# Will this change to a Trainium2 kernel pass its check?

The kernel runs 3 model parts in a row (dino, conformer, roberta) on the 8 cores of one Trainium2 chip. It is written with Tile and Bass and kept as a source tree under src/, which a build step joins into one file. The check builds it, runs it in the instruction-level simulator with the race detector on, and compares the outputs with a reference. The source before the change passes.

## The change

~~~diff
--- a/src/roberta/ffn.py
+++ b/src/roberta/ffn.py
@@ -16,14 +16,15 @@
         k, w = self.k, self.k.w[self.layer, "w_up"]
         w_of = lambda kk, j: w(kk, P * chunks[j], P)
         return Columns(self.nc, dst, per, w_of, lambda kk: k.y_T[:, kk, half(X)], KD)
-    def up_first(self, X):
+    def up_first(self, X, part):
         k = self.k
-        self._begin()
-        for b in range(4):
-            self.ps["up", X, b] = k.bank([P, 4, P])
-        dst = [self.ps["up", X, c // 4][:, c % 4, :] for c in range(KF)]
-        self.hidden = self._hidden(X, dst, range(KF), 4)
-        k.last_pe = self.hidden.by_k(*range(4))
+        if not part:
+            self._begin()
+            for b in range(4):
+                self.ps["up", X, b] = k.bank([P, 4, P])
+            dst = [self.ps["up", X, c // 4][:, c % 4, :] for c in range(KF)]
+            self.hidden = self._hidden(X, dst, range(KF), 4)
+        k.last_pe = self.hidden.by_k(2 * part, 2 * part + 1)
     def up_second(self, X, b):
         self.k.last_pe = self.hidden.rest(range(4, KD), range(4 * b, 4 * b + 4))
     def gelu_four(self, X, b, i):
--- a/src/roberta/guard.py
+++ b/src/roberta/guard.py
@@ -55,33 +55,37 @@
         order = k.banks.free
         k.banks.free = order[::-1]
         with tc.If(self.flag[X] > 0):
-            heads = k.areas["acts"].tile([P, KF, T], BF16, "hT")
-            keys, queries = (heads[0:DH, H * i : H * (i + 1), :] for i in range(2))
-            for what, to, tokens in ((KEYS, keys, slice(0, T)), (QUERIES, queries, half(X))):
-                for par in range(2):
-                    rows = self.sources[what][DH * par : DH * (par + 1), :, tokens]
-                    nc.vector.tensor_copy(to[:, par::2, tokens], rows)
-            s, turned, out = k.bank([P, T]), k.bank([P, KO, P], BF16), k.bank([P, DH])
+            sums, turned = k.bank([P, 512]), k.bank([P, KO, P], BF16)
+            s, out = sums[:, 0:T], sums[:, T : T + DH]
             tile = lambda name, *shape: k.areas["small"].tile([P, *shape], BF16, f"x_{name}", bufs=1)[:]
-            prob, probT, mix = tile("prob", T), tile("probT", 2, P), tile("mix", H, DH)
-            with tc.For_i(0, H) as h:
-                of_head = lambda x: x[:, bass.ds(h, 1), :].rearrange("p o t -> p (o t)")
-                nc.tensor.matmul(s[:], of_head(queries)[:, half(X)], of_head(keys), start=True, stop=True)
-                soft = RowSoftmax(nc, k.areas["small"], s[:], scale=SCALE)
-                soft.find_max()
-                soft.exp(prob)
-                turn_tiles(nc, lambda kc: turned[:, kc, :], lambda kc: prob[:, half(kc)], k.consts.ident[:], range(2))
-                nc.vector.tensor_copy(probT, turned[:, 0:2, :])
-                v_of = lambda kc: v[:, kc, bass.ds(h, 1), 0:DH].rearrange("p o e -> p (o e)")
-                accumulate(nc, out[:], lambda kc: probT[:, kc, :], v_of, range(2))
-                soft.invert()
-                nc.vector.tensor_scalar_mul(of_head(mix), out[:], soft.inverse[:])
+            prob, probT, mix, queries = tile("prob", T), tile("probT", 2, P), tile("mix", H, DH), tile("queries", H, P)
+            self._by_head(queries[0:DH], QUERIES, slice(0, 4), half(X))
+            for g in range(2):
+                keys = k.areas["z"].tile([P, 4 * T], BF16, "x_keys", tag="z")[0:DH].rearrange("p (h t) -> p h t", t=T)
+                self._by_head(keys, KEYS, slice(2 * g, 2 * g + 2), slice(0, T))
+                with tc.For_i(0, 4) as i:
+                    of_head = lambda x, h: x[:, bass.ds(h, 1), :].rearrange("p o t -> p (o t)")
+                    h = i + 4 * g
+                    nc.tensor.matmul(s, of_head(queries[0:DH], h), of_head(keys, i), start=True, stop=True)
+                    soft = RowSoftmax(nc, k.areas["small"], s, scale=SCALE)
+                    soft.find_max()
+                    soft.exp(prob)
+                    turn_tiles(nc, lambda kc: turned[:, kc, :], lambda kc: prob[:, half(kc)], k.consts.ident[:], range(2))
+                    nc.vector.tensor_copy(probT, turned[:, 0:2, :])
+                    v_of = lambda kc: of_head(v[:, kc, :, 0:DH], h)
+                    accumulate(nc, out, lambda kc: probT[:, kc, :], v_of, range(2))
+                    soft.invert()
+                    nc.vector.tensor_scalar_mul(of_head(mix, h), out, soft.inverse[:])
             rows = mix.rearrange("p h e -> p (h e)")
             chunk = lambda c: rows[:, P * c : P * (c + 1)]
             turn_tiles(nc, lambda c: turned[:, c, :], chunk, k.consts.ident[:], range(KO))
             for c in range(KO):
                 add_bias(nc, mixT[:, c, :], turned[:, c, :], bias_of(c), False)
-            for t in (s, turned, out):
+            for t in (sums, turned):
                 k.release(t)
         k.banks.free = order
+    def _by_head(self, to, what, chunks, tokens):
+        for par in range(2):
+            rows = self.sources[what][DH * par : DH * (par + 1), chunks, tokens]
+            self.nc.vector.tensor_copy(to[:, par::2, :], rows)
 
--- a/src/roberta/plan.py
+++ b/src/roberta/plan.py
@@ -8,7 +8,7 @@
     Area("x_in", 4),
     Area("keep", 49),
     Area("raw", 8),
-    Area("small", 11, whole=True, bufs=2),
+    Area("small", 13, whole=True, bufs=2),
     Area("acts", 12),
     Area("probs", 4, bufs=2),
     Area("z", 4, bufs=2),
--- a/src/roberta/stages.py
+++ b/src/roberta/stages.py
@@ -11,7 +11,7 @@
     PVA0 DA0 STB0 PB0 z1 flA PVA1 DA1 xTA0 xcA0@a STB1 PB1 z1 flB xTA1 xcA1 z1 exA OA10 OA11 uA1@a OA0 OA1 uA0@a
     RB1 RB0 PVB0 DB0 PVB1 DB1 z1 xTB0 xcB0@a z1 xTB1 xcB1@a z1 exB aA1
     norm_columns OB10 OB11 gelu uB1@a OB0 OB1 uB0@a aA0 w16@v gA nA0 z3@A1 z3@A0 tA0 nA1 tA1 eA4@a tA2 eA0 eA6
-    eA1 eA7 eA2 eA3 upA eA5@a yA0 yA1 yA2 geA4 geA5 geA6 geA0 geA1 geA7 yA3 geA12 geA8 geA9 geA2 geA3 geA13
+    eA1 eA7 eA2 eA3 upA0 upA1 eA5@a yA0 yA1 yA2 geA4 geA5 geA6 geA0 geA1 geA7 yA3 geA12 geA8 geA9 geA2 geA3 geA13
     geA10 geA14 geA15 geA11
 """
 ATTENTION = """
@@ -19,9 +19,9 @@
     KA3 ftB2 frB@p feB5@a KeA1@a feB0 feB1 VB0 feB2 feB3 feB6 feB7 KB2 KB3 VeA KB0 KB1 QeA1 KeB1 KeA0@a KeB0@a
     VB1 skA sqA nkA nqA VB2 skB nkB fiA STA0 gaA deA PA0 STA1 PA1 VB3 VeB RA0 RA1
     PVA0 DA0 QB0 flA PVA1 DA1 QB1 QeB0@a xTA0 xcA0@a QB2 xTA1 xcA1 QB3 QeB1@a exA OA0 sqB OA1 uA0@a nqB OA10 fiB gaB OA11 deB
-    uA1 STB0 PB0 STB1 PB1 RB1 RB0 PVB0 DB0 z1 flB PVB1 DB1 aA0 {after_A} xTB0 xcB0@a z1 xTB1 xcB1@a z1 exB aA1 gA@p
-    OB10 OB11 gelu uB1@a OB0 OB1 nA0 nA1 tA0 tA1 tA2 eA0 uB0 eA1 eA6 eA2 eA7 eA4@a eA5@a eA3 upA
-    yA0 geA0 geA1 geA2 geA3 yA1 geA4 yA2 geA8 geA9 geA5 geA10 yA3 geA11 geA6 geA7 geA12 geA13 geA14 geA15
+    uA1 STB0 PB0 STB1 PB1 RB1 RB0 PVB0 z1 flB PVB1 z1 aA0 {after_A} aA1 gA@p DB0 nA0 nA1 tA0 eA0 eA1 xTB0 xcB0@a tA1
+    eA4@a eA5@a tA2 eA6 eA7 eA2 eA3 upA0 DB1 xTB1 xcB1@a gelu upA1 exB OB10 OB11 uB1@a OB0 OB1 uB0 yA0 geA0 geA1 geA2 geA3
+    yA1 geA4 yA2 geA8 geA9 geA5 geA10 yA3 geA11 geA6 geA7 geA12 geA13 geA14 geA15
 """
 def ffn(k, steps, layer, store):
     if layer == 0:
--- a/src/roberta/steps.py
+++ b/src/roberta/steps.py
@@ -73,7 +73,7 @@
             "R": lambda: att.o_residual(X, n),
             "O": lambda: att.o_mm(X, n // 10, n % 10),
             "u": lambda: att.o_send(X, n, on_act),
-            "up": lambda: ffn.up_first(X),
+            "up": lambda: ffn.up_first(X, n),
             "y": lambda: ffn.up_second(X, n),
             "ge": lambda: ffn.gelu_four(X, *divmod(n, 4)),
             "dn": lambda: ffn.down_mm(X, n // 10, range(4 * (n % 10), 4 * (n % 10) + 4)),
~~~

## Review

The diff changes the guard branch, the area plan, two stage orders and up_first. The guard hunk moves keys from area acts to area z and drops one bank. Starting from src/roberta/plan.py in the diff: how large is each area?

~~~text
$ cat -n src/roberta/plan.py | sed -n '1,70p'
1	from src.common.arena import Area
2	from src.common.names import BF16, F32, P
3	from src.common.program import Layer
4	from src.common.stream import weight
5	from src.common.vectors import ColumnBlocks, PoolVectors
6	from src.roberta.config import D, H, KD, NL, T, VP
7	AREAS = (
8	    Area("x_in", 4),
9	    Area("keep", 49),
10	    Area("raw", 8),
11	    Area("small", 11, whole=True, bufs=2),
12	    Area("acts", 12),
13	    Area("probs", 4, bufs=2),
14	    Area("z", 4, bufs=2),
15	    Area("zn", 4, bufs=2),
16	    Area("residuals", 6, bufs=3),
17	)
18	WEIGHTS = {
19	    "w_k": (2, 16, True), "w_q": (2, 16, True), "w_v": (2, 4, True),
20	    "w_o": (1, 4, False), "w_up": (1, 32, False), "w_down": (1, 4, False),
21	}
22	VECTOR_BLOCKS = ((("b_q", "b_k", "b_v", "b_up"), P), (("g_a", "b_a"), P), (("g_m", "b_m"), 2 * P))
23	PLACES = ((64, 0), (96, 32))
24	class Roberta(Layer):
25	    def __init__(self, prog, ins, out):
26	        super().__init__(prog, "roberta", AREAS, ins, out)
27	        self.x_in = self.areas["x_in"].tile([P, 2, D], BF16, "x_in")
28	        self.u, self.res, self.fin, self.x_ps, self.rows, self.counted = {}, {}, {}, {}, {}, {}
29	        self.last_pe = self.last_sum = None
30	        self.plan_loads()
31	    def plan_loads(self):
32	        self.w = {}
33	        for layer in range(NL):
34	            for name, (per, reads, packed) in WEIGHTS.items():
35	                if name == "w_down" and layer == NL - 1:
36	                    reads += 1
37	                self.w[layer, name] = weight(f"{name}{layer}", self.ins[name][layer, :, :], per, packed, reads)
38	        self.vec = ColumnBlocks(self.nc, self.ins, *VECTOR_BLOCKS)
39	        vectors = [load.on(self.nc.scalar) for load in self.vec.loads(self.areas["small"])]
40	        self.stream.plan(*vectors, *self.w.values())
41	    def place(self):
42	        keep = self.areas["keep"]
43	        self.x_T, self.y_T = (keep.tile([P, KD, T], BF16, n) for n in ("x_T", "y_T"))
44	        self.v_tiles = [keep.tile([P, 2, H, VP], BF16, f"v{i}") for i in range(2)]
45	        self.recv = [keep.tile([P, D], BF16, f"recv{i}") for i in range(4)]
46	        for X in range(2):
47	            self.u[0, X] = self.u[1, X] = keep.tile([P, D], BF16, f"u{X}")
48	    def bias(self, name, layer, c, n=1):
49	        return self.vec(name, layer * self.vec.block_of(name).count(name) // NL + c, n)
50	    def affine(self, site, layer, kk):
51	        return tuple(self.vec(name, layer * KD + kk) for name in (("g_a", "b_a"), ("g_m", "b_m"))[site])
52	    def load_rows(self):
53	        ins, raw = self.ins, PoolVectors(self.nc, self.areas["raw"], 4, D)
54	        self.raw = raw
55	        raw.load(0, 3, ins["b_o"][0:1, :])
56	        for names, places in zip((("g_a", "b_a"), ("g_m", "b_m")), PLACES):
57	            for name, p in zip(names, places):
58	                raw.load(p, 0, ins[name][:, :])
59	        self.bo_row = self.areas["z"].tile([P, D], BF16, "bo_row", tag="z")
60	        raw.spread(self.bo_row[:], 0, 3)
61	        raw.load(PLACES[0][1], 0, ins["b_down"][:, :], add=True)
62	        raw.load(PLACES[1][1], 0, ins["b_o"][1:NL, :], add=True)
63	    def spread_rows(self):
64	        for layer in range(NL):
65	            for site in range(2):
66	                tiles = [self.areas["keep"].tile([P, D], BF16, f"row_{what}{site}{layer}") for what in "gs"]
67	                for t, p in zip(tiles, PLACES[site]):
68	                    self.raw.spread(t[:], p, layer)
69	                self.rows[site, layer] = tiles
70	        self.areas["raw"].end()
~~~

Lines 7-17 of src/roberta/plan.py give the sizes: small 11 with whole=True and bufs=2, acts 12, z 4 with bufs=2, still without units. Line 1 imports Area from src/common/arena.py. What is the unit in that file, and what does a tag mean for slots?

~~~text
$ cat -n src/common/arena.py | sed -n '1,80p'
1	from concourse.tile import free_sbuf_bytes_per_partition
2	from src.common.names import BANK, BANKS, F32, bytes_of
3	GRAIN = 32
4	class Space:
5	    def __init__(self, size):
6	        self.free = [(0, size)]
7	    def take(self, n, high=False):
8	        gaps = reversed(self.free) if high else self.free
9	        gap = next((g for g in gaps if g[1] - g[0] >= n), None)
10	        if gap is None:
11	            return None
12	        first, end = gap
13	        at = end - n if high else first
14	        i = self.free.index(gap)
15	        self.free[i : i + 1] = [g for g in ((first, at), (at + n, end)) if g[0] < g[1]]
16	        return at
17	    def give(self, at, n):
18	        self.free = sorted([*self.free, (at, at + n)])
19	        joined = []
20	        for first, end in self.free:
21	            if joined and joined[-1][1] == first:
22	                joined[-1] = (joined[-1][0], end)
23	            else:
24	                joined.append((first, end))
25	        self.free = joined
26	class Memory:
27	    def __init__(self, pool, size, grain):
28	        self.pool, self.grain, self.space = pool, grain, Space(size)
29	        self.taken = {}
30	        self.tags = 0
31	    def grains(self, n):
32	        return -(-n // self.grain) * self.grain
33	    def take(self, n, who, high=False):
34	        n = self.grains(n)
35	        at = self.space.take(n, high)
36	        if at is None:
37	            raise MemoryError(f"{who} wants {n} bytes; free: {self.space.free}; taken:\n{self.map()}")
38	        self.taken[at] = n, who
39	        return at
40	    def give(self, at):
41	        n, _ = self.taken.pop(at)
42	        self.space.give(at, n)
43	    def map(self):
44	        return "\n".join(f"  {at:6d} {n:6d} {who}" for at, (n, who) in sorted(self.taken.items()))
45	    def place(self, at, shape, dtype, name, bufs=1, tag=None):
46	        self.tags += 1
47	        return self.pool.tile(shape, dtype, name=name, tag=tag or f"{name}.{self.tags}", bufs=bufs, offset=at)
48	class Arena:
49	    def __init__(self, tc, stack):
50	        size = free_sbuf_bytes_per_partition(tc) // GRAIN * GRAIN
51	        self.sbuf = Memory(stack.enter_context(tc.sbuf_pool(name="sbuf", bufs=1)), size, GRAIN)
52	        self.psum = Memory(stack.enter_context(tc.psum_pool(name="psum", bufs=1)), BANK * BANKS, BANK)
53	    def areas(self, layer, *areas):
54	        return {a.name: Lease(self.psum if a.banks else self.sbuf, layer, a) for a in areas}
55	class Area:
56	    def __init__(self, name, kib=0, banks=0, whole=False, bufs=1):
57	        self.name, self.banks, self.whole, self.bufs = name, banks, whole, bufs
58	        self.size = BANK * banks or 1024 * kib
59	class Ring:
60	    def __init__(self, at, size, bufs, tag):
61	        self.at, self.size, self.bufs, self.tag = at, size, bufs, tag
62	class Lease:
63	    def __init__(self, memory, layer, area):
64	        self.memory, self.area, self.name = memory, area, f"{layer} {area.name}"
65	        self.rings, self.used, self.at = {}, 0, None
66	    def tile(self, shape, dtype, name, tag=None, bufs=None):
67	        tag, bufs = tag or name, bufs or self.area.bufs
68	        if tag not in self.rings:
69	            size = self.memory.grains(bytes_of(shape, dtype))
70	            self.memory.tags += 1
71	            self.rings[tag] = Ring(self._take(size * bufs, tag), size, bufs, f"{self.name}.{tag}.{self.memory.tags}")
72	        ring = self.rings[tag]
73	        assert bytes_of(shape, dtype) <= ring.size, f"{name}: larger than the first tile of {ring.tag}"
74	        return self.memory.place(ring.at, shape, dtype, name, ring.bufs, ring.tag)
75	    def _take(self, n, tag):
76	        self.used += n
77	        if self.used > self.area.size:
78	            raise MemoryError(f"{self.name}: {self.used} bytes with {tag}, its plan says {self.area.size}")
79	        if not self.area.whole:
80	            return self.memory.take(n, f"{self.name}.{tag}")
~~~

The diff rewrites the guarded branch from line 55 of src/roberta/guard.py and takes sources, flag and banks from lines above it. What do those lines set, and in which areas?

~~~text
$ cat -n src/roberta/guard.py | sed -n '1,80p'
1	import concourse.bass as bass
2	from src.common.matmul import accumulate, add_bias, turn_tiles
3	from src.common.names import ALU, AXIS, BF16, F32, I32, P
4	from src.common.softmax import RowSoftmax
5	from src.roberta.config import DH, H, KF, KO, T, half
6	SAFE_SCORE = 60.0
7	SCALE = 0.125
8	SAFE_NORM = SAFE_SCORE / SCALE
9	KEYS, QUERIES = range(2)
10	def place(k):
11	    nc, keep = k.nc, k.areas["keep"]
12	    k.head_rows = keep.tile([P, 2], BF16, "head_rows")
13	    nc.vector.memset(k.head_rows[:], 0.0)
14	    for par in range(2):
15	        nc.vector.memset(k.head_rows[DH * par : DH * (par + 1), par : par + 1], 1.0)
16	class Guard:
17	    def __init__(self, k, qT, kT):
18	        self.k, self.nc, self.sources = k, k.nc, (kT, qT)
19	        small = lambda name, X, dtype=F32, rows=P: k.areas["small"].tile([rows, 1], dtype, f"{name}{X}")
20	        self.top, self.scale = ([small(name, X) for X in range(2)] for name in ("top", "scale"))
21	        self.too_large = [small("too_large", X, BF16) for X in range(2)]
22	        self.unsafe = [small("unsafe", X, I32, 1) for X in range(2)]
23	        self.squares, self.bank, self.flag = {}, None, {}
24	    def square(self, what, X):
25	        proof = int((what, X) == (QUERIES, 1))
26	        if proof not in self.squares:
27	            tile = self.k.areas["acts"].tile([P, KF, T], BF16, "hT")
28	            self.squares[proof] = tile[:, 0:8, :].rearrange("p (w c) t -> p w c t", w=2)
29	        x, to = self.sources[what][:, :, half(X)], self.squares[proof][:, what, :, half(X)]
30	        self.nc.vector.tensor_tensor(out=to, in0=x, in1=x, op=ALU.mult)
31	    def norms(self, what, X):
32	        if self.bank is None:
33	            self.bank, self.n = self.k.bank([P, 512]), 0
34	        squares = self.squares[int((what, X) == (QUERIES, 1))]
35	        for c in range(4):
36	            out = self.bank[:, self.n : self.n + 2]
37	            self.n += 2
38	            self.k.mm(out, squares[:, what, c, half(X)], self.k.head_rows[:], True, True)
39	    def find(self, X):
40	        self.nc.vector.reduce_max(out=self.top[X][:], in_=self.bank[:, 0 : self.n], axis=AXIS.X)
41	        others = self.top[0][:] if X else 0.0
42	        self.nc.vector.tensor_scalar(self.too_large[X][:], self.top[X][:], others, SAFE_NORM, ALU.max, ALU.is_gt)
43	    def gather(self, X):
44	        self.k.mm(self.bank[:, 64:65], self.k.consts.ones[:], self.too_large[X][:], True, True)
45	    def decide(self, X):
46	        found, tensor_scalar = self.bank[:, 64:65], self.nc.vector.tensor_scalar
47	        tensor_scalar(self.scale[X][:], found, 0.5, SCALE, ALU.is_le, ALU.mult)
48	        tensor_scalar(self.unsafe[X][:], found[0:1], 0.5, None, ALU.is_gt)
49	        self.k.release(self.bank)
50	        self.bank = None
51	    def load_flag(self, X):
52	        self.flag[X] = self.nc.values_load(self.unsafe[X][:], min_val=0, max_val=1)
53	    def exact(self, X, v, mixT, bias_of):
54	        k, nc, tc = self.k, self.nc, self.k.tc
55	        order = k.banks.free
56	        k.banks.free = order[::-1]
57	        with tc.If(self.flag[X] > 0):
58	            heads = k.areas["acts"].tile([P, KF, T], BF16, "hT")
59	            keys, queries = (heads[0:DH, H * i : H * (i + 1), :] for i in range(2))
60	            for what, to, tokens in ((KEYS, keys, slice(0, T)), (QUERIES, queries, half(X))):
61	                for par in range(2):
62	                    rows = self.sources[what][DH * par : DH * (par + 1), :, tokens]
63	                    nc.vector.tensor_copy(to[:, par::2, tokens], rows)
64	            s, turned, out = k.bank([P, T]), k.bank([P, KO, P], BF16), k.bank([P, DH])
65	            tile = lambda name, *shape: k.areas["small"].tile([P, *shape], BF16, f"x_{name}", bufs=1)[:]
66	            prob, probT, mix = tile("prob", T), tile("probT", 2, P), tile("mix", H, DH)
67	            with tc.For_i(0, H) as h:
68	                of_head = lambda x: x[:, bass.ds(h, 1), :].rearrange("p o t -> p (o t)")
69	                nc.tensor.matmul(s[:], of_head(queries)[:, half(X)], of_head(keys), start=True, stop=True)
70	                soft = RowSoftmax(nc, k.areas["small"], s[:], scale=SCALE)
71	                soft.find_max()
72	                soft.exp(prob)
73	                turn_tiles(nc, lambda kc: turned[:, kc, :], lambda kc: prob[:, half(kc)], k.consts.ident[:], range(2))
74	                nc.vector.tensor_copy(probT, turned[:, 0:2, :])
75	                v_of = lambda kc: v[:, kc, bass.ds(h, 1), 0:DH].rearrange("p o e -> p (o e)")
76	                accumulate(nc, out[:], lambda kc: probT[:, kc, :], v_of, range(2))
77	                soft.invert()
78	                nc.vector.tensor_scalar_mul(of_head(mix), out[:], soft.inverse[:])
79	            rows = mix.rearrange("p h e -> p (h e)")
80	            chunk = lambda c: rows[:, P * c : P * (c + 1)]
~~~

src/common/arena.py lines 66-78 show a ring per tag: its slot size comes from the first tile. By line 58 the area sizes are in KiB. The shown part of src/roberta/guard.py puts squares and heads in hT of acts. The new keys tile uses tag z, so which lines of src take tiles of area z?

~~~text
$ grep -rnE 'areas\[|tag="|\.end\(\)|, "hT"|\.begin\(' src
src/dino/down.py:19:    with k.areas["down"] as lease, k.areas["rows_ps"] as turned_ps:
src/dino/down.py:20:        ps = k.areas["down_ps"]
src/dino/down.py:47:        ps.end()
src/dino/down.py:51:    k.w_down.end()
src/dino/down.py:52:    k.areas["mlp"].end()
src/dino/down.py:53:    k.areas["keep"].end()
src/dino/sidejobs.py:36:        self.run(lambda: k.vec.turn(bank, k.consts.ident), lambda: k.vec.store(k.areas["keep"]))
src/dino/start.py:13:        k.areas["ln1"] as lease,
src/dino/start.py:14:        k.areas["turned_ps"] as turn_ps,
src/dino/start.py:15:        k.areas["qk_ps"] as qk_ps,
src/dino/start.py:19:        stage.begin()
src/dino/start.py:22:    k.areas["x_in"].end()
src/dino/start.py:127:        k.areas["x_in"].end(*(f"xt0_{i}" for i in range(3)), *(f"xt{c}" for c in range(1, NC)), "ln1_row")
src/dino/start.py:128:        k.raw_q.end()
src/dino/start.py:129:        k.raw_k.end()
src/dino/start.py:171:        k.raw_v.end()
src/dino/ln2.py:76:    lease = k.areas["ln2"]
src/dino/ln2.py:78:    bank = lambda i: k.areas["mlp_ps"].tile([P, 512], F32, f"b{i}")
src/dino/ln2.py:97:        w.end()
src/dino/ln2.py:117:    lease.end()
src/dino/guard.py:9:    nc, keep = k.nc, k.areas["keep"]
src/dino/plan.py:38:        x_in, ins, keep = self.areas["x_in"], self.ins, self.areas["keep"]
src/dino/plan.py:94:        keep, att = self.areas["keep"], self.areas["attention"]
src/dino/plan.py:116:        mlp = self.areas["mlp"]
src/dino/attention.py:141:    with k.areas["exps"] as lease, k.areas["attention_ps"] as ps:
src/dino/attention.py:146:        with k.areas["exact"] as exact:
src/dino/attention.py:150:    k.areas["attention"].end()
src/dino/gate_up.py:22:    act = k.areas["gates"].tile([P, 2 * TL], F32, "act")
src/dino/gate_up.py:48:    k.gate[c].end()
src/dino/gate_up.py:49:    k.up[c].end()
src/dino/gate_up.py:53:        banks = [k.areas["mlp_ps"].tile([P, 512], F32, f"b{b}") for b in (i, i + 1)]
src/dino/gate_up.py:63:        k.areas[name].end()
src/dino/gate_up.py:64:    k.areas["mlp"].end("h2all")
src/schedule.py:53:            bank = self.dino.areas["down_ps"].tile([P, 1024], BF16, "vectors", tag="down")
src/common/arena.py:98:            self.end()
src/common/stream.py:36:                load.end()
src/common/stream.py:42:            load.end()
src/roberta/stages.py:28:        k.areas["x_in"].end()
src/roberta/norm.py:10:        self.z = k.areas["z"].tile([P, D], BF16, "z")
src/roberta/norm.py:11:        self.moments = Moments(k.prog, k.areas["small"], 3, EPS)
(106 lines in all)
~~~

Lines 53-78 of src/roberta/guard.py showed the old exact branch through its loop over heads. The step tokens in src/roberta/stages.py are moved by the diff, and up_first gains n through src/roberta/steps.py, a diff file. What does each token run, and on which arguments?

~~~text
$ cat -n src/roberta/steps.py | sed -n '1,80p'
1	import re
2	from src.common.names import ACTF
3	from src.common.norm import EXP, NEWTON, POW
4	from src.common.stream import BRISK
5	from src.roberta.attention import Attention
6	from src.roberta.ffn import Ffn
7	from src.roberta.guard import KEYS, QUERIES
8	from src.roberta.norm import Norm
9	from src.roberta.start import make_columns, read_input, start_residual, turn_input
10	class Steps:
11	    def __init__(self, k, layer, prev):
12	        self.k, self.layer, self.prev = k, layer, prev
13	        self.att, self.ffn = Attention(k, layer), Ffn(k, layer)
14	        self.norms = {}
15	    def norm(self, site, X):
16	        if (site, X) not in self.norms:
17	            self.norms[site, X] = Norm(self.k, site, self.layer, X)
18	        return self.norms[site, X]
19	    def ffn_side(self):
20	        return self if self.ffn.started or self.prev is None else self.prev
21	    def __call__(self, text):
22	        for token in text.split():
23	            self.run(token)
24	    def run(self, token):
25	        k, att, ffn = self.k, self.att, self.ffn
26	        if token in ("exp", "gelu"):
27	            return k.prog.preload(ACTF.Exp if token == "exp" else ACTF.Gelu_apprx_tanh)
28	        if token == "exp_ln":
29	            return k.prog.preload_exp_ln()
30	        if token in ("columns", "norm_columns"):
31	            return make_columns(k, *((0,) if token == "columns" else (1, 2)))
32	        if weights := re.fullmatch(r"w(\d+)(@v)?", token):
33	            behind = k.last_sum if weights.group(2) else k.last_pe
34	            return k.stream.run_kib(256 * int(weights.group(1)), behind=behind, depth=BRISK)
35	        if throwaway := re.fullmatch(r"z(\d+)(?:@(f?)([AB])(\d))?", token):
36	            n, site, half_name, ch = throwaway.groups()
37	            return k.warm(int(n), k.counted[site == "f", "AB".index(half_name), int(ch)] if half_name else None)
38	        token, _, engine = token.partition("@")
39	        on_act = engine == "a"
40	        kind, half_name, index = re.fullmatch(r"([A-Za-z]+?)([AB])(\d*)", token).groups()
41	        X, n = "AB".index(half_name), int(index or 0)
42	        if kind in ("a", "g", "n", "t", "e", "r", "fa", "fg", "fn", "ft", "fe", "fr"):
43	            site = int(kind[0] == "f")
44	            owner = self.ffn_side() if site else self
45	            return self.norm_step(owner.norm(site, X), site, kind[-1], n, on_act, engine)
46	        return {
47	            "T": lambda: turn_input(k, X, n),
48	            "c": lambda: read_input(k, X, n, on_act),
49	            "k": lambda: att.qk_by_k("w_k", X, n),
50	            "q": lambda: att.qk_by_k("w_q", X, n),
51	            "rs": lambda: start_residual(k, X),
52	            "V": lambda: att.v_mm(X, (2 * n, 2 * n + 1)),
53	            "Ve": lambda: att.v_evac(X, on_act),
54	            "K": lambda: att.qk_mm("w_k", X, n),
55	            "Q": lambda: att.qk_mm("w_q", X, n),
56	            "Ke": lambda: att.qk_evac("w_k", X, n, on_act),
57	            "Qe": lambda: att.qk_evac("w_q", X, n, on_act),
58	            "sk": lambda: att.guard.square(KEYS, X),
59	            "sq": lambda: att.guard.square(QUERIES, X),
60	            "nk": lambda: att.guard.norms(KEYS, X),
61	            "nq": lambda: att.guard.norms(QUERIES, X),
62	            "fi": lambda: att.guard.find(X),
63	            "ga": lambda: att.guard.gather(X),
64	            "de": lambda: att.guard.decide(X),
65	            "fl": lambda: att.guard.load_flag(X),
66	            "ex": lambda: att.exact(X),
67	            "ST": lambda: att.probs_mm(X, n),
68	            "P": lambda: att.probs_exp(X, n),
69	            "PV": lambda: att.values(X, n),
70	            "D": lambda: att.divide(X, n),
71	            "xT": lambda: att.mix_T(X, n),
72	            "xc": lambda: att.mix_T_evac(X, n, on_act),
73	            "R": lambda: att.o_residual(X, n),
74	            "O": lambda: att.o_mm(X, n // 10, n % 10),
75	            "u": lambda: att.o_send(X, n, on_act),
76	            "up": lambda: ffn.up_first(X),
77	            "y": lambda: ffn.up_second(X, n),
78	            "ge": lambda: ffn.gelu_four(X, *divmod(n, 4)),
79	            "dn": lambda: ffn.down_mm(X, n // 10, range(4 * (n % 10), 4 * (n % 10) + 4)),
80	            "DN": lambda: ffn.down_both(X, range(4 * n, 4 * n + 4)),
~~~

The order of steps decides which tiles are live when exact takes z slots; the diff shows only some lines of src/roberta/stages.py. What are the complete orders before the change, and how do after_A and the layers connect?

~~~text
$ cat -n src/roberta/stages.py | sed -n '1,80p'
1	from src.common.arena import BankQueue
2	from src.common.home import HOME_SENT
3	from src.common.names import ALU
4	from src.roberta.config import NL
5	from src.roberta.steps import Steps
6	from src.roberta.traffic import open_block
7	FIRST = """
8	    TA0 cA0@a kA0 TA1 cA1@a qA0 kA1 TA2 cA2@a qA1 kA2 TA3 cA3@a columns qA2 kA3 qA3 KeA0@a KeA1@a QeA0 QeA1
9	    VA0 VA1 TB0 cB0 TB1 cB1@a TB2 cB2 TB3 cB3@a skA VA2 VA3 VeA@a rsA kB0 kB1 kB2 kB3 nkA KeB0@a KeB1@a rsB qB0 qB1
10	    qB2 qB3 QeB1 QeB0 skB VB0 nkB VB1 sqA nqA VB2 fiA STA0 gaA deA PA0 STA1 PA1 VB3 VeB sqB RA0 RA1 nqB fiB gaB deB
11	    PVA0 DA0 STB0 PB0 z1 flA PVA1 DA1 xTA0 xcA0@a STB1 PB1 z1 flB xTA1 xcA1 z1 exA OA10 OA11 uA1@a OA0 OA1 uA0@a
12	    RB1 RB0 PVB0 DB0 PVB1 DB1 z1 xTB0 xcB0@a z1 xTB1 xcB1@a z1 exB aA1
13	    norm_columns OB10 OB11 gelu uB1@a OB0 OB1 uB0@a aA0 w16@v gA nA0 z3@A1 z3@A0 tA0 nA1 tA1 eA4@a tA2 eA0 eA6
14	    eA1 eA7 eA2 eA3 upA eA5@a yA0 yA1 yA2 geA4 geA5 geA6 geA0 geA1 geA7 yA3 geA12 geA8 geA9 geA2 geA3 geA13
15	    geA10 geA14 geA15 geA11
16	"""
17	ATTENTION = """
18	    fuB1 VA0 QA2 QA0 KA2 VA1 KA0 VA2 QA1 KA1 QA3 QeA0@a faB0 faB1 {after_B} fgB@p fnB0 ftB0 fnB1 VA3 ftB1 feB4@a
19	    KA3 ftB2 frB@p feB5@a KeA1@a feB0 feB1 VB0 feB2 feB3 feB6 feB7 KB2 KB3 VeA KB0 KB1 QeA1 KeB1 KeA0@a KeB0@a
20	    VB1 skA sqA nkA nqA VB2 skB nkB fiA STA0 gaA deA PA0 STA1 PA1 VB3 VeB RA0 RA1
21	    PVA0 DA0 QB0 flA PVA1 DA1 QB1 QeB0@a xTA0 xcA0@a QB2 xTA1 xcA1 QB3 QeB1@a exA OA0 sqB OA1 uA0@a nqB OA10 fiB gaB OA11 deB
22	    uA1 STB0 PB0 STB1 PB1 RB1 RB0 PVB0 DB0 z1 flB PVB1 DB1 aA0 {after_A} xTB0 xcB0@a z1 xTB1 xcB1@a z1 exB aA1 gA@p
23	    OB10 OB11 gelu uB1@a OB0 OB1 nA0 nA1 tA0 tA1 tA2 eA0 uB0 eA1 eA6 eA2 eA7 eA4@a eA5@a eA3 upA
24	    yA0 geA0 geA1 geA2 geA3 yA1 geA4 yA2 geA8 geA9 geA5 geA10 yA3 geA11 geA6 geA7 geA12 geA13 geA14 geA15
25	"""
26	def ffn(k, steps, layer, store):
27	    if layer == 0:
28	        k.areas["x_in"].end()
29	        scratch = k.consts.scratch[:, 0:1]
30	        k.nc.gpsimd.tensor_tensor(out=scratch, in0=scratch, in1=scratch, op=ALU.add)
31	    steps("w10 rA aB0 aB1 gB nB0 nB1" if layer == 0 else "w14 rA aB0 aB1 gB@p nB0 nB1")
32	    steps("DNA0 DNA1 tB0 eB0 eB1 eB2 eB3 tB1 tB2 eB4 eB5 eB6 eB7 DNA2")
33	    steps.ffn.up(1, range(0, 2))
34	    steps("DNA3 fuA0 fuA1 rB")
35	    steps.ffn.up(1, range(2, 4))
36	    steps("w6")
37	    if layer == 0:
38	        store(4)
39	    steps.ffn.up_pipeline(1, range(4, 9))
40	    steps("faA0 faA1 fgA@p fnA0 fnA1 frA@p")
41	    steps.ffn.up(1, range(9, 10))
42	    steps.ffn.up_pipeline(1, range(10, 15))
43	    steps.ffn.up(1, range(15, 16))
44	    steps("exp dnB0 dnB1 dnB2 dnB3 fuB0 ftA0 feA0 feA1 feA2 feA3 ftA1 ftA2 feA4@a feA5@a feA6@a feA7@a")
45	    steps("dnB10 dnB11 dnB12 dnB13")
46	def last_ffn(k, steps, store):
47	    steps("rA aB0 aB1 gB@p nB0 nB1")
48	    steps("dnA0 dnA1 dnA2 dnA3 fuA0 tB0 eB0 eB1 eB2 eB3 tB1 tB2 eB4 eB5 eB6 eB7")
49	    steps("dnA10 dnA11 dnA12 dnA13 fuA1 rB faA0 faA1 fgA@p")
50	    store(8, k.last_pe)
51	    steps.norm(1, 0).finish_half()
52	    steps.ffn.up(1, range(0, 1))
53	    steps.ffn.up_pipeline(1, range(1, 15))
54	    steps.ffn.up(1, range(15, 16))
55	    steps("exp_ln dnB0 dnB1 dnB2 dnB3 fuB0 dnB20 dnB21 dnB22 dnB23 fuB2 faB0 dnB30 dnB31 dnB32 dnB33 fuB3 faB2 faB3")
56	    steps("fgB@x")
57	    steps.norm(1, 1).finish_half()
58	def layers(k, store):
59	    k.banks = BankQueue(k.arena.psum)
60	    open_block(k)
61	    k.spread_rows()
62	    steps = None
63	    for layer in range(NL):
64	        steps = Steps(k, layer, steps)
65	        if layer == 0:
66	            steps(FIRST)
67	        else:
68	            k.banks.order()
69	            steps(ATTENTION.format(after_A="w16@v" if layer == 1 else "w12@v", after_B="w16@v"))
70	        if layer < NL - 1:
71	            ffn(k, steps, layer, store)
72	        else:
73	            last_ffn(k, steps, store)
74	    k.exchange.sent(HOME_SENT, [t[:] for t in k.fin.values()], block=True)
~~~

Line 10 of src/roberta/norm.py puts z in the ring that keys now use, and ATTENTION has aA0 ahead of exB, with rA later, in ffn or last_ffn (src/roberta/stages.py 22, 31, 47). Open hazards: z slots held across exB; up banks held at exB; split start flags; the gelu table before Exp; SBUF growth. Who reads z last?

~~~text
$ cat -n src/roberta/norm.py | sed -n '1,75p'
1	from src.common.names import ALU, BF16, P
2	from src.common.norm import Moments
3	from src.common.turns import Turn
4	from src.roberta.config import D, EPS, NL, col, feat, half
5	from src.roberta.traffic import gather, receive, store
6	class Norm:
7	    PARTS = (range(0, 4), range(4, 6), range(6, 8))
8	    def __init__(self, k, site, layer, X):
9	        self.k, self.nc, self.site, self.layer, self.X = k, k.nc, site, layer, X
10	        self.z = k.areas["z"].tile([P, D], BF16, "z")
11	        self.moments = Moments(k.prog, k.areas["small"], 3, EPS)
12	    def add(self, ch):
13	        z, u = self.z[:, col(ch)], self.k.u[self.site, self.X][:, col(ch)]
14	        inst = self.nc.vector.tensor_tensor(out=z, in0=u, in1=receive(self.k, self.site, self.X, ch), op=ALU.add)
15	        self.k.counted[self.site, self.X, ch] = self.moments.count(z)
16	        self.k.last_sum = inst
17	        return inst
18	    def finish(self, how):
19	        self.moments.finish(how)
20	    def normalize(self, ch):
21	        if ch == 0:
22	            k, dst = self.k, self.k.x_T if self.site else self.k.y_T
23	            self.zn = k.areas["zn"].tile([P, D], BF16, "zn")
24	            affine = lambda kk: k.affine(self.site, self.layer, kk)
25	            self.turn = Turn(
26	                k.prog, self.zn, self.moments, lambda n: k.bank([P, n * P], BF16), lambda kk: dst[:, kk, half(self.X)],
27	                affine, features=lambda kk: feat(self.site, kk), done_with=k.release,
28	            )
29	        return self.turn.normalize(col(ch), self.z[:, col(ch)])
30	    def transpose(self, part):
31	        self.turn.turn(self.PARTS[part])
32	    def evacuate(self, kk, on_act):
33	        self.turn.read(kk, on_act)
34	    def residual(self, eng):
35	        gain, shift = self.k.rows[self.site, self.layer]
36	        res = self.k.areas["residuals"].tile([P, D], BF16, "res")
37	        eng.tensor_tensor(out=res[:], in0=self.zn[:], in1=gain[:], op=ALU.mult)
38	        eng.tensor_tensor(out=res[:], in0=res[:], in1=shift[:], op=ALU.add)
39	        self.k.res[1 - self.site, self.X] = res
40	    def finish_half(self):
41	        k, nc, z, m, (g_row, s_row) = self.k, self.nc, self.z, self.moments, self.k.rows[1, NL - 1]
42	        out = k.fin[self.X] = k.areas["residuals"].tile([P, D], BF16, "fin", tag="res")
43	        if self.X == 0:
44	            m.scale_centred(out[:], z[:], g_row[:])
45	            m.finish_scaled(out[:], out[:], s_row[:])
46	            gather(k, 0)
47	            return store(k, 0, 0)
48	        a, b = col(4), col(5)
49	        for cols in (a, b):
50	            m.scale_centred(out[:, cols], z[:, cols], g_row[:, cols])
51	        m.finish_scaled(out[:, a], out[:, a], s_row[:, a])
52	        gather(k, 1, 4)
53	        nc.scalar.mul(out[:, b], out[:, b], m.rstd)
54	        nc.vector.tensor_tensor(out=out[:, b], in0=out[:, b], in1=s_row[:, b], op=ALU.add)
55	        gather(k, 1, 5)
56	        store(k, 1, 4, 5)
~~~

src/roberta/norm.py lines 13-29 read z in add and normalize; residual reads zn, so within lines 8-39 rA does not hold z. But bo_row (src/roberta/plan.py 59) also sits in tag z, and line 12 of stages.py has RB1 RB0 after exA. The R and PV tokens lead to src/roberta/attention.py: does o_residual read bo_row, and what banks are held?

~~~text
$ cat -n src/roberta/attention.py | sed -n '52,131p'
52	                add_bias(self.nc, dst[:, c, half(X)], ps[:, i, :], k.bias(bias, self.layer, c), True)
53	        else:
54	            both = spread_inner(k.bias(bias, self.layer, 2 * g, 2), P)
55	            self.nc.vector.tensor_tensor(out=dst[:, cs, half(X)], in0=ps[:], in1=both, op=ALU.add)
56	        k.release(ps)
57	    def probs_mm(self, X, g):
58	        k = self.k
59	        st = self.ps["st", X, g] = k.bank([P, 2, 2, 2, P], n=2)
60	        for pair in range(2):
61	            c = 2 * g + pair
62	            for kc in range(2):
63	                for par in range(2):
64	                    rows = slice(64 * par, 64 * (par + 1))
65	                    keys, queries = self.kT[rows, c, half(kc)], self.qT[rows, c, half(X)]
66	                    k.mm(st[:, par, pair, kc, :], keys, queries, True, True)
67	    def probs_exp(self, X, g):
68	        k, st = self.k, self.ps["st", X, g]
69	        p = self.pT[X, g] = k.areas["probs"].tile([P, 2, 2, 2, P], BF16, "pT")
70	        flat = lambda t: t[:].rearrange("p a b c q -> p (a b c q)")
71	        self.nc.scalar.activation(out=flat(p), in_=flat(st), func=ACTF.Exp, scale=self.guard.scale[X][:])
72	        k.release(st)
73	    def values(self, X, g):
74	        k = self.k
75	        ps = self.ps["pv", X, g] = k.bank([P, 4, VP])
76	        for i in range(4):
77	            pair, par = divmod(i, 2)
78	            for kc in range(2):
79	                v = self.v[:, kc, 4 * g + i, 0 : DH + 1]
80	                k.mm(ps[:, i, 0 : DH + 1], self.pT[X, g][:, par, pair, kc, :], v, kc == 0, kc == 1)
81	    def divide(self, X, g):
82	        k, ps = self.k, self.ps["pv", X, g]
83	        mix = self.mix[X, g] = k.areas["small"].tile([P, 256], BF16, "mix")
84	        rec = k.areas["small"].tile([P, 4], ps.dtype, "rec")
85	        self.nc.vector.reciprocal(rec[:], ps[:, :, DH])
86	        divide(self.nc, mix[:].rearrange("p (h e) -> p h e", h=4), ps[:, :, 0:DH], rec[:])
87	        k.release(ps)
88	    def mix_T(self, X, g):
89	        k = self.k
90	        if X not in self.mixT:
91	            self.mixT[X] = k.areas["small"].tile([P, KO, P], BF16, "mixT")
92	        ps = self.ps["xT", X, g] = k.bank([P, 2, P], BF16)
93	        for j in range(2):
94	            k.transpose(ps[:, j, :], self.mix[X, g][:, P * j : P * (j + 1)])
95	    def mix_T_evac(self, X, g, on_act):
96	        k, ps = self.k, self.ps["xT", X, g]
97	        for j in range(2):
98	            c = 2 * g + j
99	            add_bias(self.nc, self.mixT[X][:, c, :], ps[:, j, :], k.bias("b_v", self.layer, c), on_act)
100	        k.release(ps)
101	    def exact(self, X):
102	        self.guard.exact(X, self.v, self.mixT[X], lambda c: self.k.bias("b_v", self.layer, c))
103	    def o_residual(self, X, ch):
104	        k = self.k
105	        ps = self.ps["o", X, ch] = k.bank([P, 512])
106	        k.last_pe = add_rows(self.nc, ps[:], k.consts.half_ident[:], k.res[0, X][:, col(ch)], first=True)
107	    def o_mm(self, X, ch, g):
108	        k, ps, w = self.k, self.ps["o", X, ch], self.k.w[self.layer, "w_o"]
109	        for kk in (2 * g, 2 * g + 1):
110	            k.mm(ps[:], self.mixT[X][:, kk, :], w(kk, col(ch).start, 512), False, kk == KO - 1)
111	    def o_send(self, X, ch, on_act=True):
112	        k, ps = self.k, self.ps["o", X, ch]
113	        copy(self.nc, k.u[0, X][:, col(ch)], ps[:], on_act)
114	        k.release(ps)
115	        send(k, 0, X, ch, k.u[0, X])
~~~

src/roberta/attention.py lines 103-106 read k.res[0, X] in o_residual, not bo_row by name; one bank per pv, xT and o tile, two per st. Following bo_row from src/roberta/plan.py 59, plus the names that decide banks and column products: where are bo_row, by_k, class Columns, BankQueue and preload defined or read?

~~~text
$ grep -rnE 'bo_row|def by_k|class (Columns|BankQueue|Turn)|def (bank|release|rest|warm|preload|start_residual|order)\b|areas\["(z|small|acts)"\]|BANKS =|^D, |"free;|LoadActFuncSet|hT"|y_T' src
src/dino/units.py:7:HEAD2_BANKS = (0, 2)
src/dino/start.py:30:    def warm(self, n, behind=None):
src/common/arena.py:99:class BankQueue:
src/common/arena.py:104:    def bank(self, shape, dtype=F32, n=1):
src/common/arena.py:113:    def release(self, t):
src/common/arena.py:115:    def order(self):
src/common/names.py:12:BANKS = 8
src/common/turns.py:7:class Turn:
src/common/matmul.py:8:def warm(nc, zeros, acc, n):
src/common/matmul.py:19:class Columns:
src/common/matmul.py:22:    def by_k(self, *ks):
src/common/matmul.py:28:    def rest(self, ks, js):
src/common/program.py:17:    def warm(self, n, acc, behind=None):
src/common/program.py:22:    def preload(self, func):
src/roberta/norm.py:10:        self.z = k.areas["z"].tile([P, D], BF16, "z")
src/roberta/norm.py:11:        self.moments = Moments(k.prog, k.areas["small"], 3, EPS)
src/roberta/norm.py:22:            k, dst = self.k, self.k.x_T if self.site else self.k.y_T
src/roberta/start.py:25:        k.last_pe = k.vec.make(i, ps[:], k.consts.ident, k.areas["small"])
src/roberta/start.py:27:def start_residual(k, X):
src/roberta/start.py:30:    k.nc.vector.tensor_tensor(out=res[:], in0=x, in1=k.bo_row[:], op=ALU.add)
src/roberta/guard.py:19:        small = lambda name, X, dtype=F32, rows=P: k.areas["small"].tile([rows, 1], dtype, f"{name}{X}")
src/roberta/guard.py:27:            tile = self.k.areas["acts"].tile([P, KF, T], BF16, "hT")
src/roberta/guard.py:58:            heads = k.areas["acts"].tile([P, KF, T], BF16, "hT")
src/roberta/guard.py:65:            tile = lambda name, *shape: k.areas["small"].tile([P, *shape], BF16, f"x_{name}", bufs=1)[:]
src/roberta/guard.py:70:                soft = RowSoftmax(nc, k.areas["small"], s[:], scale=SCALE)
src/roberta/plan.py:39:        vectors = [load.on(self.nc.scalar) for load in self.vec.loads(self.areas["small"])]
src/roberta/plan.py:43:        self.x_T, self.y_T = (keep.tile([P, KD, T], BF16, n) for n in ("x_T", "y_T"))
src/roberta/plan.py:59:        self.bo_row = self.areas["z"].tile([P, D], BF16, "bo_row", tag="z")
src/roberta/plan.py:60:        raw.spread(self.bo_row[:], 0, 3)
src/roberta/plan.py:71:    def bank(self, shape, dtype=F32, n=1):
src/roberta/plan.py:73:    def release(self, t):
src/roberta/plan.py:81:    def warm(self, n, behind=None):
src/roberta/attention.py:11:        self.qT, self.kT = (k.areas["acts"].tile([P, 4, T], BF16, n) for n in ("qT", "kT"))
src/roberta/attention.py:83:        mix = self.mix[X, g] = k.areas["small"].tile([P, 256], BF16, "mix")
src/roberta/attention.py:84:        rec = k.areas["small"].tile([P, 4], ps.dtype, "rec")
src/roberta/attention.py:91:            self.mixT[X] = k.areas["small"].tile([P, KO, P], BF16, "mixT")
src/roberta/ffn.py:14:            self.hT = self.k.areas["acts"].tile([P, KF, T], BF16, "hT")
src/roberta/ffn.py:18:        return Columns(self.nc, dst, per, w_of, lambda kk: k.y_T[:, kk, half(X)], KD)
src/roberta/ffn.py:50:        read = [*k.w[self.layer, "w_up"].tiles(), k.y_T]
~~~

src/roberta/start.py line 30 is the one printed read of k.bo_row, in start_residual (rsA, rsB, ahead of exA at stages.py 9-11), so tag z has no held slot at exA. The grep pointed to by_k in src/common/matmul.py line 22. Does a second by_k call on chunks 2 and 3 keep the sums of chunks 0 and 1?

~~~text
$ cat -n src/common/matmul.py | sed -n '1,60p'
1	from src.common.names import ACTF, ALU, P
2	def accumulate(nc, out, lhs_of, rhs_of, ks, first=True, last=True, **how):
3	    for i, k in enumerate(ks):
4	        mm = nc.tensor.matmul(out, lhs_of(k), rhs_of(k), start=first and i == 0, stop=last and i == len(ks) - 1, **how)
5	    return mm
6	def add_rows(nc, out, ident, rows, first=False, last=False):
7	    return nc.tensor.matmul(out, ident, rows, start=first, stop=last)
8	def warm(nc, zeros, acc, n):
9	    last = None
10	    for _ in range(n):
11	        last = nc.tensor.matmul(acc, zeros[:, 0:P], zeros[:, 0 : acc.shape[1]], start=True, stop=True)
12	    return last
13	def bank_slices(tiles, n, per):
14	    out = []
15	    for t in tiles:
16	        for bank in range(t.shape[1] // 512):
17	            out += [t[:, bank * 512 + i * n : bank * 512 + (i + 1) * n] for i in range(per)]
18	    return out
19	class Columns:
20	    def __init__(self, nc, dst, per, w_of, h_of, kt):
21	        self.nc, self.dst, self.per, self.w_of, self.h_of, self.kt = nc, dst, per, w_of, h_of, kt
22	    def by_k(self, *ks):
23	        for k in ks:
24	            for j, out in enumerate(self.dst):
25	                ends = dict(start=k == 0 and j % self.per == 0, stop=k == self.kt - 1)
26	                mm = self.nc.tensor.matmul(out, self.w_of(k, j), self.h_of(k), skip_group_check=True, **ends)
27	        return mm
28	    def rest(self, ks, js):
29	        for j in js:
30	            w_of = lambda k: self.w_of(k, j)
31	            mm = accumulate(self.nc, self.dst[j], w_of, self.h_of, ks, first=False, skip_group_check=True)
32	        return mm
33	    def whole(self, *js):
34	        for j in js or range(len(self.dst)):
35	            mm = accumulate(self.nc, self.dst[j], lambda k: self.w_of(k, j), self.h_of, range(self.kt))
36	        return mm
37	def turn_tiles(nc, dst_of, src_of, ident, ks):
38	    for k in ks:
39	        last = nc.tensor.transpose(dst_of(k), src_of(k), ident)
40	    return last
41	def copy(nc, out, in_, on_act):
42	    return nc.scalar.copy(out, in_) if on_act else nc.vector.tensor_copy(out, in_)
43	def add_bias(nc, out, in_, bias, on_act):
44	    if on_act:
45	        return nc.scalar.activation(out, in_, ACTF.Identity, bias=bias)
46	    return nc.vector.tensor_scalar(out, in_, bias, None, ALU.add)
47	def activate(nc, func, pairs, bias_of):
48	    for j, (out, in_) in pairs:
49	        last = nc.scalar.activation(out, in_, func, bias=bias_of(j))
50	    return last
51	def scale_and_shift(nc, out, in_, gain, shift, on_act, func=ACTF.Identity):
52	    if on_act:
53	        return nc.scalar.activation(out, in_, func, bias=shift, scale=gain)
54	    assert func == ACTF.Identity
55	    return nc.vector.tensor_scalar(out, in_, gain, shift, ALU.mult, ALU.add)
~~~

src/common/matmul.py line 25 sets start only for k == 0, so by_k(2, 3) adds to the sums of by_k(0, 1). Still open are the banks held at exB, SBUF growth, and the Exp after the gelu preload. The earlier grep placed BankQueue at src/common/arena.py line 99: what does bank do with an empty queue, and where does a whole area take its memory?

~~~text
$ cat -n src/common/arena.py | sed -n '79,122p'
79	        if not self.area.whole:
80	            return self.memory.take(n, f"{self.name}.{tag}")
81	        if self.at is None:
82	            self.at = self.memory.take(self.area.size, self.name)
83	        return self.at + self.used - n
84	    def end(self, *tags):
85	        if self.area.whole:
86	            assert not tags, "it ends as a whole"
87	            self.memory.give(self.at)
88	            self.rings, self.used, self.at = {}, 0, None
89	            return
90	        for tag in tags or list(self.rings):
91	            ring = self.rings.pop(tag)
92	            self.used -= ring.size * ring.bufs
93	            self.memory.give(ring.at)
94	    def __enter__(self):
95	        return self
96	    def __exit__(self, kind, *_):
97	        if kind is None:
98	            self.end()
99	class BankQueue:
100	    def __init__(self, psum):
101	        self.psum, self.at = psum, psum.take(BANK * BANKS, "banks")
102	        self.free = list(range(BANKS))
103	        self.held = {}
104	    def bank(self, shape, dtype=F32, n=1):
105	        free = self.free
106	        starts = [b for b in free if n == 1 or (b % 2 == 0 and b + 1 in free)]
107	        first = min(starts, key=lambda b: max(free.index(b + i) for i in range(n)))
108	        for i in range(n):
109	            free.remove(first + i)
110	        t = self.psum.place(self.at + BANK * first, shape, dtype, f"b{first}")
111	        self.held[id(t)] = (t, range(first, first + n))
112	        return t
113	    def release(self, t):
114	        self.free.extend(self.held.pop(id(t))[1])
115	    def order(self):
116	        ((_, (held,)),) = self.held.values()
117	        self.free.sort(key=lambda b: (b // 2 != held // 2, b))
118	    def end(self):
119	        assert not self.held
120	        self.psum.give(self.at)
~~~

Banks, the z ring and the start flags are worked out on read lines below. SBUF room for 2 KiB more, the Exp after the gelu preload, and the ordering between loop passes of the shared bank stay open and are weighed as likely harmless. Does the changed kernel pass?

## Verdict

1. The change moves exact's keys from hT to tag z and its queries to small, puts s and out in one bank, splits up_first, and in ATTENTION moves exB behind upA1.
2. z ring: its slot holds 2048 bytes if D is 1024, and keys need 4*256*2 = 2048 (T likely 256; arena.py 67-74). Before exA of layer 0, bo_row is read by rsA and rsB (start.py 30). Before exB of later layers, nA0 and nA1 have read z (norm.py 29); residual reads zn (37). No slot waits for a later reader.
3. hT: in ATTENTION, exact no longer takes it.
4. Banks in the new order: RB1 and RB0 hold 2, PVB0 and PVB1 2. After DB0 3 remain, upA0 adds 4, DB1 frees 1, exB takes 2: 2+4+2 = 8, the size of BankQueue (arena.py 102). order's single held bank is likely the one fuB1 sends.
5. Sums: start is set for k == 0 (matmul.py 25), so by_k(2, 3) accumulates.
6. Shared bank: within a pass, s is read by exp before out is written, through prob and probT. Between passes the order likely comes from For_i; open.
7. Weightiest and open: SBUF room for small at 13 KiB, and Exp after the gelu preload; both are likely fine, the latter if tables are reloaded by function. The kernel likely passes.

Forecast: passes.

## The check

~~~text
tile_stack_dino_conformer_roberta_b.py: 49 modules, 3615 lines
Relative error of output 0 in the simulator: 2.994e-03
Relative error of output 1 in the simulator: 4.664e-03
Relative error of output 2 in the simulator: 7.109e-03
1 passed
~~~

## What the pass rests on

The check passed, with relative errors of at most 7.109e-03. The choice most exposed is the ring in which exact takes its two key tiles: line 11 of src/roberta/stages.py runs PB0 and PB1 before exA, and line 12 runs PVB0 and PVB1 after it. What happens when the keys go to ring pT of area probs instead of ring z?

Taking keys from ring z guards against a wait for a reader that comes later. In layer 0, PB0 and PB1 take both slots of ring pT before exA, and values reads those tiles only in PVB0 and PVB1 after exA (attention.py 69 and 80). With keys in ring pT, exact must wait for a pT tile of half B to be released, while its readers stand behind exact in program order. Tile's scheduler should find this cycle at the build.

~~~diff
--- a/src/roberta/guard.py
+++ b/src/roberta/guard.py
@@ -61,7 +61,7 @@
             prob, probT, mix, queries = tile("prob", T), tile("probT", 2, P), tile("mix", H, DH), tile("queries", H, P)
             self._by_head(queries[0:DH], QUERIES, slice(0, 4), half(X))
             for g in range(2):
-                keys = k.areas["z"].tile([P, 4 * T], BF16, "x_keys", tag="z")[0:DH].rearrange("p (h t) -> p h t", t=T)
+                keys = k.areas["probs"].tile([P, 4 * T], BF16, "x_keys", tag="pT")[0:DH].rearrange("p (h t) -> p h t", t=T)
                 self._by_head(keys, KEYS, slice(2 * g, 2 * g + 2), slice(0, T))
                 with tc.For_i(0, 4) as i:
                     of_head = lambda x, h: x[:, bass.ds(h, 1), :].rearrange("p o t -> p (o t)")
~~~

Likely a deadlock at the build: Tile's scheduler should report a wait for a tile slot of ring pT, with x_keys of exact waiting for a slot held by two pT tiles.

~~~text
tile_stack_dino_conformer_roberta_b.py: 49 modules, 3615 lines
E   concourse.bass_interp.DeadlockException: Deadlock detected!
E   Tile x_keys_19241 (needed by I-19232, BassTileConditionalBlock from src/roberta/guard.py:57) is waiting for a slot of tag 'roberta probs.pT.729' of pool 'sbuf' (bufs=2); all of that tag's slots are held by pT_19161, pT_19207.
E   If the tiles on a line above must be live at the same time, raise bufs= for their tag or give some of them another tag.
E   If tiles on the same bytes must be live at the same time, give one of them other bytes, for example with offset= or a larger ring window.
Core 0 deadlocked waiting for tile slot x_keys_19241 (space=SB, bytes=262144, tag=Some("roberta probs.pT.729_sbuf_95")) in I-19232
(cores stuck: [0]; every core's waits and its program are in check.log)
1 failed
~~~

## Why

In src/roberta/guard.py, exact takes both x_keys tiles from tag z, a ring of two slots. In layer 0, rsA and rsB read bo_row before exA; in later layers nA0 and nA1 read half A's z before exB, while residual reads zn. With x_keys in ring pT, Tile's scheduler stopped the build: both slots were held by pT tiles. The message names no half or layer; the order fits exA in layer 0, which stands after PB0 and PB1 and before PVB0 and PVB1, the readers of their tiles. The runs do not isolate the bank count, the shared bank, SBUF room or the gelu preload. Here exact's key tiles held where earlier tiles of their ring had their last reads ahead of exact, and failed where tiles still to be read held both slots.

Read before the verdict: src/roberta/plan.py:1-70, src/common/arena.py:1-80, src/roberta/guard.py:1-80, src/roberta/steps.py:1-80, src/roberta/stages.py:1-80, src/roberta/norm.py:1-75, src/roberta/attention.py:52-131, src/common/matmul.py:1-60, src/common/arena.py:79-122.
